# Will this change to a Trainium2 kernel pass its check?

The kernel runs 3 model parts in a row (loftr, wavlm, wan) on the 8 cores of one Trainium2 chip. It is written with Tile and Bass and kept as a source tree under src/, which a build step joins into one file. The check builds it, runs it in the instruction-level simulator with the race detector on, and compares the outputs with a reference. The source before the change passes.

## The change

~~~diff
--- a/src/common/exchange.py
+++ b/src/common/exchange.py
@@ -5,8 +5,8 @@
         incs = [cc.remote_dma_broadcast_einops(dst, src, remote_sem=got, **how) for got, (dst, src) in zip(cc.sems, pairs)]
         for got, inc, (dst, _) in zip(cc.sems, incs, pairs):
             cc.wait_inc(got, inc, acquire=[dst])
-def gather(tc, *pairs, pattern=GATHER):
-    _sends(tc, pairs, repeat=pattern)
+def gather(tc, *pairs, pattern=GATHER, stream=None):
+    _sends(tc, pairs, stream=stream, repeat=pattern)
 def scatter(tc, *pairs, pattern=SCATTER):
     _sends(tc, pairs, rearrange=pattern)
 def quiet_gather(tc, dst, src, pattern, after):
--- a/src/common/norms.py
+++ b/src/common/norms.py
@@ -3,7 +3,7 @@
 ACT = mybir.ActivationFunctionType
 def over_tiles(ap, kt):
     return ap.unsqueeze(1).to_broadcast([ap.shape[0], kt, ap.shape[-1]])
-def center_and_scale(h, *, x, xb, ready, ones, banks, c, sq, rs, out, kt, n, eps):
+def center_and_scale(h, *, x, xb, ready, ones, banks, c, sq, rs, out, kt, n, eps, fill=lambda n: None, gaps=(3, 5)):
     nc, pe, act, dve = h.nc, h.pe, h.act, h.dve
     d = float(kt * 128)
     b0, b1 = (b[:, 0:n] for b in banks)
@@ -11,6 +11,7 @@
         ready(k)
         ins = nc.tensor.matmul(b0, lhsT=ones, rhs=xb[:, k, :], start=k == 0, stop=k == kt - 1)
     summed = pe.up(ins)
+    fill(gaps[0])
     dve.wait(pe, summed)
     centred = dve.up(nc.vector.scalar_tensor_tensor(c, over_tiles(b0, kt), -1.0 / d, x, ALU.mult, ALU.add))
     act.wait(dve, centred)
@@ -19,6 +20,7 @@
     for k in range(kt):
         ins = nc.tensor.matmul(b1, lhsT=ones, rhs=sq[:, k, :], start=k == 0, stop=k == kt - 1)
     act.wait(pe, pe.up(ins))
+    fill(gaps[1])
     scale = rsqrt(h, rs, b1, 1.0 / d, eps)
     dve.wait(act, scale)
     return dve.up(nc.vector.tensor_tensor(out, c, over_tiles(rs, kt), ALU.mult))
--- a/src/common/warm.py
+++ b/src/common/warm.py
@@ -3,4 +3,9 @@
     for _ in range(count):
         ins = h.nc.tensor.matmul(bank[:, :], lhsT=k["ident"][:, :], rhs=rhs, start=True, stop=True)
     return h.pe.up(ins)
+def filler(h, k, bank):
+    def fill(count):
+        if count:
+            warm(h, k, bank, count)
+    return fill
 
--- a/src/loftr/attend.py
+++ b/src/loftr/attend.py
@@ -1,20 +1,21 @@
 from concourse import mybir
-from src.loftr.config import HEADS, KT, N, NA, PAIRS
+from src.loftr.config import KT, N, NA
 ALU, ACT = mybir.AluOpType, mybir.ActivationFunctionType
 BF16 = mybir.dt.bfloat16
-def inside(h, k, t, q):
+def inside(h, k, t):
     nc, pe, dve = h.nc, h.pe, h.dve
-    pe.wait(dve, q)
     mask = k["causal"][:, :].unsqueeze(1).to_broadcast([N, 6, N])
     for part in range(2):
         bank = h.bank[4 + part]
-        for i in range(3):
-            p = part * 3 + i
-            ins = nc.tensor.matmul(
-                bank[0:N, i * 160 : (i + 1) * 160], lhsT=t["l_kT"][:, p, :], rhs=t["l_qbd"][:, p, :, :], start=True, stop=True
-            )
+        for i in range(6):
+            head = part * 6 + i
+            for name, cols in (("l_qa", slice(0, NA)), ("l_qb", slice(NA, N))):
+                ins = nc.tensor.matmul(
+                    bank[0:N, i * N + cols.start : i * N + cols.stop], lhsT=t["l_kT"][:, head // 2, :], rhs=t[name][:, head, cols],
+                    start=True, stop=True,
+                )
         dve.wait(pe, pe.up(ins))
-        out = t["l_sm"][:, part * 6 : part * 6 + 6, :]
+        out = t["l_sm"][:, part * 6 : part * 6 + 6, 0:N]
         have = dve.up(nc.vector.tensor_tensor(out, bank[0:N, 0:480].rearrange("p (a n) -> p a n", n=N), mask, ALU.mult))
     return have
 def before(h, k, t):
@@ -33,17 +34,11 @@
         bank = h.bank[2 + part]
         for i in range(6):
             head = part * 6 + i
-            pair, hh = divmod(head, 2)
             out = bank[:, i * 65 : (i + 1) * 65]
-            nc.tensor.matmul(out[0:N], lhsT=t["l_sm"][:, head, :], rhs=t["l_v1"][:, head, :], start=True, stop=False, skip_group_check=True)
-            nc.tensor.matmul(
-                out[0:NA], lhsT=t["l_qbd"][:, pair, hh, 0:NA], rhs=t["l_pab"][:, pair * 65 : pair * 65 + 65],
-                start=False, stop=False, skip_group_check=True,
-            )
-            ins = nc.tensor.matmul(
-                out[NA:N], lhsT=t["l_qbd"][:, pair, hh, NA:N], rhs=t["l_pab"][:, 390 + pair * 65 : 390 + pair * 65 + 65],
-                start=False, stop=True, skip_group_check=True,
-            )
+            pab = t["l_pab"][:, :].rearrange("p (b k e) -> p b k e", b=2, e=65)
+            nc.tensor.matmul(out, lhsT=t["l_sm"][:, head, :], rhs=t["l_v1"][:, head, :], start=True, stop=False)
+            nc.tensor.matmul(out, lhsT=t["l_qa"][:, head, :], rhs=pab[:, 0, head // 2, :], start=False, stop=False)
+            ins = nc.tensor.matmul(out, lhsT=t["l_qb"][:, head, :], rhs=pab[:, 1, head // 2, :], start=False, stop=True)
         dve.wait(pe, pe.up(ins))
         src = bank[0:N, 0:390].rearrange("p (a e) -> p a e", e=65)
         den = t["l_rs"][0:N, part * 6 : part * 6 + 6]
--- a/src/loftr/close.py
+++ b/src/loftr/close.py
@@ -1,5 +1,6 @@
 from concourse import mybir
 from src.common import matmul, norms
+from src.common.warm import filler
 from src.loftr.config import B_M, EPS, G_M, KT, N
 ALU, ACT = mybir.AluOpType, mybir.ActivationFunctionType
 BF16 = mybir.dt.bfloat16
@@ -12,12 +13,13 @@
     x1 = dve.up(nc.vector.tensor_tensor(t["l_x1"][:, :, :], h.bank[5][:, 0:480].rearrange("p (k n) -> p k n", n=N), t["l_xT"][:, :, :], ALU.add))
     act.wait(dve, x1)
     return x1, act.up(nc.scalar.copy(t["l_x1b"][:, :, :], t["l_x1"][:, :, :]))
-def second_norm(h, k, t, x1b):
+def second_norm(h, k, t, x1b, between):
     norms.center_and_scale(
         h, x=t["l_x1"][:, :, :], xb=t["l_x1b"], ready=lambda i: i or h.pe.wait(h.act, x1b), ones=k["ones"][:, :],
         banks=(h.bank[1], h.bank[2]), c=t["l_c"][:, :, :], sq=t["l_sq"][:, :, :], rs=t["l_rs"][:, :],
-        out=t["l_n"][:, :, :], kt=KT, n=N, eps=EPS,
+        out=t["l_n"][:, :, :], kt=KT, n=N, eps=EPS, fill=filler(h, k, h.bank[3]), gaps=(3, 0),
     )
+    between()
     return norms.gain_and_bias(h, x=t["l_n"], out=t["l_h"], gain=k["vecs"][:, G_M : G_M + KT], bias=k["vecs"][:, B_M : B_M + KT], kt=KT)
 def feed_forward(h, k, t, have):
     nc, pe, act, dve = h.nc, h.pe, h.act, h.dve
--- a/src/loftr/front.py
+++ b/src/loftr/front.py
@@ -55,10 +55,9 @@
     act.wait(dve, low)
     up = act.up(nc.scalar.activation(e[:, :], e[:, :], ACT.Exp))
     dve.wait(act, up)
-    for rows, out in outs:
-        shape = dict(n=N)
-        z = bank[rows, 0:480].rearrange("p (k n) -> p k n", **shape)
-        x = e[rows, :].rearrange("p (k n) -> p k n", **shape)
+    for rows, out, cols in outs:
+        z = bank[rows, 0:480].rearrange("p (k n) -> p k n", n=N)[:, :, cols]
+        x = e[rows, :].rearrange("p (k n) -> p k n", n=N)[:, :, cols]
         ins = nc.vector.scalar_tensor_tensor(out, z, 1.0, x, ALU.add, ALU.max)
     return dve.up(ins)
 def _weights(h, s, name):
@@ -75,7 +74,7 @@
     matmul.bias_cols(nc, h.bank[3][:, 0:480], t["l_bias"][0:6, 1, :], k["pick80"], 6, N)
     keys = pe.up(matmul.weight_cols(nc, h.bank[3], t["l_wk"], hT, range(KT), 6, N, wait=_weights(h, s, "k")))
     vals = pe.up(matmul.token_rows(nc, h.bank[4:6], hT, t["l_wv"], t["l_bv"], k["ones"], KT, N, 384, wait=_weights(h, s, "v")))
-    kT = feature_map(h, h.bank[3], keys, t["l_e1"], [(slice(0, 128), t["l_kT"][:, :, :])])
+    kT = feature_map(h, h.bank[3], keys, t["l_e1"], [(slice(0, 128), t["l_kT"][:, :, :], slice(0, N))])
     act.wait(pe, vals)
     for part in range(2):
         src = h.bank[4 + part][0:N, 0:384].rearrange("p (a b) -> p a b", b=64)
@@ -85,10 +84,12 @@
     nc, pe = h.nc, h.pe
     matmul.bias_cols(nc, h.bank[6][:, 0:480], t["l_bias"][0:6, 0, :], k["pick80"], 6, N)
     qs = pe.up(matmul.weight_cols(nc, h.bank[6], t["l_wq"], t["l_h"], range(KT), 6, N))
-    return feature_map(
-        h, h.bank[6], qs, t["l_e2"],
-        [(slice(0, 64), t["l_qbd"][0:64, :, 0, :]), (slice(64, 128), t["l_qbd"][64:128, :, 1, :])],
-    )
+    outs = []
+    for half in range(2):
+        rows = slice(half * 64, half * 64 + 64)
+        for name, cols in (("l_qa", slice(0, NA)), ("l_qb", slice(NA, N))):
+            outs.append((rows, t[name][rows, half : 12 : 2, cols], cols))
+    return feature_map(h, h.bank[6], qs, t["l_e2"], outs)
 def states(h, k, t, kT, v1):
     nc, pe, act, dve = h.nc, h.pe, h.act, h.dve
     pe.wait(dve, kT)
--- a/src/loftr/layer.py
+++ b/src/loftr/layer.py
@@ -2,12 +2,15 @@
 from src.common.warm import warm
 from src.common.lanes import GELU, LN_EXP
 from src.loftr import attend, close, front
+from src.wan import crosskv
 def _names(t, *names):
     return [t["l_" + n] for n in names]
 def opening(h, s, k, t, ins):
     nc = h.nc
     with h.section("loftr_front", [*s.ring, s.small, s.rows]):
-        nc.gpsimd.memset(t["l_qbd"][:, :, :, :], 0.0)
+        nc.gpsimd.memset(t["l_qa"][:, :, :], 0.0)
+        nc.gpsimd.memset(t["l_qb"][:, :, :], 0.0)
+        nc.gpsimd.memset(t["l_sm"][:, :, 80:128], 0.0)
         zeroed = h.pool.up(nc.gpsimd.memset(t["l_v1"][:, :, :], 1.0))
         front.loads(h, s, k, t, ins)
         h.table(LN_EXP)
@@ -33,30 +36,38 @@
         h.dve.holds(*_names(t, "xT", "c", "sq", "rs", "n", "h", "kT", "e1", "v1", "send"), *used)
         h.dve.holds(*(k[n] for n in ("ident", "ones", "vecs")))
         h.act.holds(*_names(t, "c", "sq", "e1", "v1", "knat", "send", "n", "h"), k["vecs"], *used)
-        h.pool.holds(t["l_qbd"], *(k[n] for n in ("flip", "swap", "causal", "pick80", "pick64", "earlier", "every", "percore", "cols", "table", "eye")))
+        h.pool.holds(*_names(t, "qa", "qb", "sm"), *(k[n] for n in ("flip", "swap", "causal", "pick80", "pick64", "earlier", "every", "percore", "cols", "table", "eye")))
+def queries(h, k, t):
+    with h.section("loftr_queries"):
+        front.queries(h, k, t)
+        warm(h, k, h.bank[3], 4)
+        h.pe.holds(*_names(t, "wq", "h", "bias"), k["ident"], k["pick80"], h.bank[6], h.bank[3])
+        h.act.holds(t["l_e2"])
+        h.dve.holds(*_names(t, "e2", "qa", "qb"), h.bank[6])
 def inside(h, k, t):
     with h.section("loftr_inside"):
-        attend.inside(h, k, t, front.queries(h, k, t))
-        vectors.turn(h, k["vecs"], t["l_vrows"], 12, 24, k["ident"], h.bank[7])
-        warm(h, k, h.bank[3], 4)
-        h.pe.holds(*_names(t, "kT", "qbd", "vrows", "wq", "h", "bias"), k["ident"], k["pick80"], *h.bank[3:8])
-        h.act.holds(t["l_e2"])
-        h.dve.holds(*_names(t, "sm", "e2", "qbd"), k["causal"], k["vecs"], *h.bank[4:8])
+        attend.inside(h, k, t)
+        vectors.turn(h, k["vecs"], t["l_vrows"], 12, 24, k["ident"], h.bank[6])
+        h.pe.holds(*_names(t, "kT", "qa", "qb", "vrows"), k["ident"], *h.bank[4:7])
+        h.dve.holds(t["l_sm"], k["causal"], k["vecs"], *h.bank[4:7])
 def prefix(h, k, t):
     with h.section("loftr_prefix"):
         attend.before(h, k, t)
-        warm(h, k, h.bank[7], 10)
-        h.pe.holds(t["l_got"], k["earlier"], k["every"], k["ident"], *h.bank[0:2], h.bank[7])
+        h.pe.holds(t["l_got"], k["earlier"], k["every"], *h.bank[0:2])
         h.act.holds(t["l_pre"], h.bank[0])
         h.dve.holds(t["l_pre"], h.bank[1])
-def closing(h, k, t):
+def closing(h, k, t, n):
     with h.section("loftr_close"):
+        counts = []
+        banks = [h.bank[3], h.bank[4]]
         mixed = attend.mix(h, k, t)
         x1, x1b = close.project(h, k, t, mixed)
-        have = close.second_norm(h, k, t, x1b)
+        have = close.second_norm(h, k, t, x1b, lambda: counts.extend(crosskv.project(h, k, n, banks)))
         h.table(GELU)
+        crosskv.store(h, n, banks, counts)
+        h.pe.holds(n["n_memT"], n["n_wckv"], n["n_bckv"], at=counts[1])
         y = close.feed_forward(h, k, t, have)
-        h.pe.holds(*_names(t, "sm", "v1", "qbd", "pab", "mix", "mixT", "x1b", "sq", "h", "hid", "wo", "wup", "wdown", "bias"), *h.bank)
+        h.pe.holds(*_names(t, "sm", "v1", "qa", "qb", "pab", "mix", "mixT", "x1b", "sq", "h", "hid", "wo", "wup", "wdown", "bias"), *h.bank)
         h.pe.holds(*(k[n] for n in ("ident", "ones", "pick80")))
         h.dve.holds(*_names(t, "rs", "mix", "x1", "xT", "c", "sq", "n", "h", "y"), k["vecs"], *h.bank)
         h.act.holds(*_names(t, "mixT", "x1", "x1b", "c", "sq", "hid", "n", "h"), k["vecs"], *h.bank)
--- a/src/loftr/plan.py
+++ b/src/loftr/plan.py
@@ -19,14 +19,15 @@
     ("l_kT", [128, 6, 80], BF16, "AC", 9472),
     ("l_e1", [128, 480], F32, "AC", 10432),
     ("l_e2", [128, 480], F32, "AC", 12352),
-    ("l_qbd", [128, 6, 2, 80], BF16, "AC", 14272),
+    ("l_qa", [128, 12, 128], BF16, "WM", 0),
+    ("l_qb", [128, 12, 128], BF16, "WM", 3072),
     ("l_v1", [80, 12, 65], BF16, "AC", 16192),
     ("l_knat", [80, 768], BF16, "AC", 17760),
     ("l_send", [128, 780], BF16, "AC", 19296),
     ("l_got", [128, 780], BF16, "AC", 26496),
     ("l_pre", [128, 780], BF16, "AC", 28064),
     ("l_pab", [128, 780], BF16, "AC", 29632),
-    ("l_sm", [80, 12, 80], BF16, "AC", 33344),
+    ("l_sm", [80, 12, 128], BF16, "WM", 6144),
     ("l_x1", [128, 6, 80], F32, "AC", 36864),
     ("l_mix", [80, 768], BF16, "AC", 10432),
     ("l_mixT", [128, 6, 80], BF16, "AC", 12352),
--- a/src/schedule.py
+++ b/src/schedule.py
@@ -37,23 +37,22 @@
         loftr_front.later_loads(s, l, ins, ("o",))
     wavlm.zeros(h, k, w)
     exchange.scatter(tc, (l["l_got"][:, :], l["l_send"][:, :]), pattern=exchange.ROWS)
-    loftr.inside(h, k, l)
-    wan.mem_columns(h, k, n)
+    loftr.queries(h, k, l)
     with h.section("small_wavlm", [s.late]):
         wavlm_loads.small_loads(h, s.late, nc.scalar, k, w, ins)
     loftr.prefix(h, k, l)
     exchange.scatter(tc, (l["l_pab"][:, :], l["l_pre"][:, :]), pattern=exchange.ROWS)
-    wan.cross_project(h, k, n)
+    loftr.inside(h, k, l)
+    wan.mem_columns(h, k, n)
     with h.section("small_wan", [s.late]):
         wan_loads.vector_rows(h, s.late, nc.scalar, k["rows2"], ins)
     with s.block(h, "stream_wavlm", gate=l["l_pab"]):
         loftr_front.later_loads(s, l, ins, ("mup", "mdown"))
         wavlm_loads.loads(s, w, ins)
-        wan_loads.slot_columns(h, s, n, ins)
+    loftr.closing(h, k, l, n)
     exchange.quiet_gather(
         tc, n["n_kv2g"][:, :, :, :, :].rearrange("p t a r c -> p (t a) r c"), flat(n["n_kvs2"], "p t a c -> p (t a) c"),
         "R p j c -> S p j R c", l["l_pab"][:, :])
-    loftr.closing(h, k, l)
     wavlm.vector_table(h, k, w)
     wan.cond(h, k, n)
     wavlm.project(h, s, k, w, l["l_y"], l["l_y"][:, :, 0:NA])
@@ -69,39 +68,41 @@
         wan_loads.late_small(h, s.late, nc.sync, n, ins)
     exchange.gather(tc, *((flat(w[f"w_xg{c}"]), flat3(w[f"w_nb{c}"])) for c in range(2)))
     wan.modulation(h, k, n)
-    exchange.gather(tc, (n["n_modg"][:, :].rearrange("p (r c) -> p r c", r=8), n["n_msend"][:, :]))
+    exchange.gather(tc, (n["n_modg"][:, :].rearrange("p (r c) -> p r c", r=8), n["n_msend"][:, :]), stream="mod")
     exchange.quiet_gather(tc, y0_all[:, :, :], l["l_ynat"][:, :], "R p f -> S R p f", w["w_xg1"][:, :, :, :])
-    with s.block(h, "stream_cross", gate=w["w_xg1"]):
-        wan_loads.square(s, n, ins, "cq", range(0, 3))
+    with s.block(h, "stream_slots", gate=w["w_xg1"]):
+        wan_loads.slot_columns(h, s, n, ins)
+        wan_loads.square(s, n, ins, "cq", range(0, 1))
     wavlm.feed_forward(h, k, w)
     exchange.scatter(tc, *((flat(w[f"w_parts{c}"]), flat(w[f"w_part{c}"])) for c in range(2)))
     wan.spread(h, k, n)
     wan.fold(h, n, range(0, 6))
     wan.keep_warm(h, k, 8)
     with s.block(h, "stream_o", gate=w["w_parts1"]):
-        wan_loads.square(s, n, ins, "o", range(0, 3))
+        wan_loads.square(s, n, ins, "cq", range(1, 3))
     wavlm.finish(h, k, w)
     wan.input_norm(h, k, n, w)
     exchange.gather(tc, (flat(n["n_ng"]), flat3(n["n_wn"])))
     wan.rope_tables(h, k, n)
     with s.block(h, "stream_cq", gate=n["n_ng"]):
         wan_loads.square(s, n, ins, "cq", range(3, 4))
-        wan_loads.square(s, n, ins, "o", range(3, 4))
-        wan_loads.square(s, n, ins, "co", range(0, 1))
+        wan_loads.square(s, n, ins, "o", range(0, 1))
     wan.keep_warm(h, k, 8)
     wan.queries_keys(h, k, n)
     exchange.gather(tc, (n["n_sg"][:, :], n["n_srow"][:, :]), pattern="R p f -> S (R p) f")
     wan.values_rope(h, k, n)
     wan.keep_warm(h, k, 6, bank=5)
     with s.block(h, "stream_co", gate=n["n_sg"]):
-        wan_loads.square(s, n, ins, "co", range(1, 4))
+        wan_loads.square(s, n, ins, "o", range(1, 4))
+        wan_loads.square(s, n, ins, "co", range(0, 2))
     wan.self_attention(h, k, n)
     exchange.scatter(tc, (flat(n["n_recv"]), flat(n["n_send"])))
     wan.keep_warm(h, k, 10)
     wan.zeros(h, n)
     wavlm.rows_out(h, k, w)
     wan.token_stages(h, k, n, w)
-    with s.block(h, "stream_ffn"):
+    with s.block(h, "stream_ffn", gate=n["n_recv"]):
+        wan_loads.square(s, n, ins, "co", range(2, 4))
         wan_loads.feed_forward(s, n, ins)
     exchange.gather(tc, *((flat(n[f"n_hg{c}"]), flat3(n[f"n_h3{c}"])) for c in range(4)))
     exchange.quiet_gather(tc, y1_all[:, :, :], w["w_ynat"][:, :], "R p f -> S R p f", n["n_hg3"][:, :, :, :])
--- a/src/wan/crosskv.py
+++ b/src/wan/crosskv.py
@@ -19,16 +19,21 @@
         have = lane.up(copy(t["n_memT"][:, b * 4 : b * 4 + 4, :], view.rearrange("p (k r) -> p k r", r=256)))
         pe.wait(lane, have)
 def project(h, k, t, banks):
-    nc, pe, act, dve = h.nc, h.pe, h.act, h.dve
+    nc, pe = h.nc, h.pe
+    counts = []
     for tt, bank in enumerate(banks):
         out = bank[:, 0:384]
         nc.tensor.matmul(out, lhsT=k["ones"][0:1, :], rhs=t["n_bckv"][0:1, :], start=True, stop=False)
         for kk in range(12):
             ins = nc.tensor.matmul(out, lhsT=t["n_memT"][:, kk, tt * 128 : tt * 128 + 128], rhs=t["n_wckv"][:, kk, :], start=False, stop=kk == 11)
-        done = pe.up(ins)
+        counts.append(pe.up(ins))
+    return counts
+def store(h, t, banks, counts):
+    nc, act, dve = h.nc, h.act, h.dve
+    for tt, bank in enumerate(banks):
         lane, copy = (act, nc.scalar.copy) if tt else (dve, nc.vector.tensor_copy)
-        lane.wait(pe, done)
-        lane.up(copy(t["n_kvs2"][:, tt, :, :], out.rearrange("p (a c) -> p a c", a=2)))
+        lane.wait(h.pe, counts[tt])
+        lane.holds(t["n_kvs2"], at=lane.up(copy(t["n_kvs2"][:, tt, :, :], bank[:, 0:384].rearrange("p (a c) -> p a c", a=2))))
 def keys(h, k, t, banks):
     nc, pe, act, dve = h.nc, h.pe, h.act, h.dve
     vecs = k["vecs2"]
--- a/src/wan/layer.py
+++ b/src/wan/layer.py
@@ -26,12 +26,6 @@
         h.pe.holds(*_names(t, "mem", "memT"), k["ident"], *h.bank[0:3])
         h.act.holds(t["n_memT"], h.bank[1])
         h.dve.holds(t["n_memT"], h.bank[0], h.bank[2])
-def cross_project(h, k, t):
-    with h.section("wan_cross_project"):
-        crosskv.project(h, k, t, h.bank[3:5])
-        h.pe.holds(*_names(t, "memT", "wckv", "bckv"), k["ones"], *h.bank[3:5])
-        h.act.holds(t["n_kvs2"], h.bank[4])
-        h.dve.holds(t["n_kvs2"], h.bank[3])
 def cross_keys(h, k, t):
     with h.section("wan_keys"):
         crosskv.keys(h, k, t, h.bank[0:3])
--- a/src/wan/tokens.py
+++ b/src/wan/tokens.py
@@ -1,6 +1,7 @@
 import math
 from concourse import mybir
 from src.common import attend, matmul, norms
+from src.common.warm import filler
 from src.wan.config import D, EPS, GATE1, KT, N, SCALE, SCALE2, SHIFT2
 ALU, ACT = mybir.AluOpType, mybir.ActivationFunctionType
 def tiles(bank, n=N):
@@ -107,7 +108,7 @@
     norms.center_and_scale(
         h, x=t["n_x3"][:, :, :], xb=t["n_x3b"], ready=lambda i: i % 6 or h.pe.wait(h.act, x3b[i // 6]), ones=k["ones"][:, :],
         banks=(h.bank[6], h.bank[7]), c=t["n_c"][:, :, :], sq=t["n_sq"][:, :, :], rs=t["n_rs"][:, :],
-        out=t["n_n"][:, :, :], kt=KT, n=N, eps=EPS,
+        out=t["n_n"][:, :, :], kt=KT, n=N, eps=EPS, fill=filler(h, k, h.bank[5]), gaps=(5, 8),
     )
     return norms.gain_and_bias(
         h, x=t["n_n"], out=None, gain=t["n_mods"][:, SCALE2 : SCALE2 + 12], bias=t["n_mods"][:, SHIFT2 : SHIFT2 + 12], kt=KT,
--- a/src/wavlm/close.py
+++ b/src/wavlm/close.py
@@ -1,5 +1,6 @@
 from concourse import mybir
 from src.common import ffn, matmul, norms
+from src.common.warm import filler
 from src.wavlm.config import B_A, B_M, EPS, G_A, G_M, KT, N
 ALU = mybir.AluOpType
 BF16 = mybir.dt.bfloat16
@@ -7,7 +8,7 @@
     norms.center_and_scale(
         h, x=t[x][:, :, :], xb=t[xb], ready=lambda i: i or h.pe.wait(h.act, count), ones=k["ones"][:, :],
         banks=(h.bank[6], h.bank[7]), c=t["w_c"][:, :, :], sq=t["w_sq"][:, :, :], rs=t["w_rs"][:, :],
-        out=t["w_c"][:, :, :], kt=KT, n=N, eps=EPS,
+        out=t["w_c"][:, :, :], kt=KT, n=N, eps=EPS, fill=filler(h, k, h.bank[2]),
     )
     return norms.gain_and_bias(h, x=t["w_c"], out=t[out], gain=k["vecs2"][:, gain : gain + KT], bias=k["vecs2"][:, bias : bias + KT], kt=KT)
 def project(h, k, t, x):
~~~

## Review

src/schedule.py gives the order of sections, streams, gathers and scatters around the moved calls loftr.inside, loftr.closing and the quiet gather of n_kvs2. Which blocks stand before and after each moved line?

~~~text
$ cat -n src/schedule.py | sed -n '1,80p'
1	from src.common import consts, exchange
2	from src.common.arena import Arena, BF16
3	from src.common.lanes import Hands, Lane
4	from src.common.stream import Stream
5	from src.loftr import front as loftr_front
6	from src.loftr import layer as loftr
7	from src.loftr import plan as loftr_plan
8	from src.loftr.config import NA, NB
9	from src.wan import layer as wan
10	from src.wan import loads as wan_loads
11	from src.wan import plan as wan_plan
12	from src.wavlm import layer as wavlm
13	from src.wavlm import plan as wavlm_plan
14	from src.wavlm import qkv as wavlm_loads
15	def flat(t, pattern="p a b c -> p a (b c)"):
16	    return t[:, :, :, :].rearrange(pattern)
17	def flat3(t):
18	    return t[:, :, :].rearrange("p a b -> p (a b)")
19	def run(tc, ins, outs):
20	    nc = tc.nc
21	    arena = Arena(nc)
22	    h = Hands(tc)
23	    s = Stream(tc)
24	    s.small, s.rows, s.late, s.v = (Lane(tc, None, n) for n in ("small", "rows", "late", "v"))
25	    k = arena.plan(consts.ROWS)
26	    l, w, n = arena.plan(loftr_plan.ROWS), arena.plan(wavlm_plan.ROWS), arena.plan(wan_plan.ROWS)
27	    ins = {name: v[:] for name, v in ins.items()}
28	    ins["table"] = nc.inline_tensor(consts.table_data(), name="table_in")[:, :]
29	    ins["percore"] = nc.inline_tensor(consts.per_core_data().reshape(8 * 128, consts.PER_CORE), name="percore_in")[:, :]
30	    y0_all = nc.dram_tensor("y0_all", [8, 80, 768], BF16)
31	    y1_all = nc.dram_tensor("y1_all", [8, 64, 768], BF16)
32	    loftr.opening(h, s, k, l, ins)
33	    with s.block(h, "stream_loftr", small=s.late):
34	        wan_loads.mem_rows(s, n, ins)
35	        wan_loads.cross_columns(s, n, ins)
36	        wan_loads.bias_rows(s.late, nc.sync, n, ins)
37	        loftr_front.later_loads(s, l, ins, ("o",))
38	    wavlm.zeros(h, k, w)
39	    exchange.scatter(tc, (l["l_got"][:, :], l["l_send"][:, :]), pattern=exchange.ROWS)
40	    loftr.inside(h, k, l)
41	    wan.mem_columns(h, k, n)
42	    with h.section("small_wavlm", [s.late]):
43	        wavlm_loads.small_loads(h, s.late, nc.scalar, k, w, ins)
44	    loftr.prefix(h, k, l)
45	    exchange.scatter(tc, (l["l_pab"][:, :], l["l_pre"][:, :]), pattern=exchange.ROWS)
46	    wan.cross_project(h, k, n)
47	    with h.section("small_wan", [s.late]):
48	        wan_loads.vector_rows(h, s.late, nc.scalar, k["rows2"], ins)
49	    with s.block(h, "stream_wavlm", gate=l["l_pab"]):
50	        loftr_front.later_loads(s, l, ins, ("mup", "mdown"))
51	        wavlm_loads.loads(s, w, ins)
52	        wan_loads.slot_columns(h, s, n, ins)
53	    exchange.quiet_gather(
54	        tc, n["n_kv2g"][:, :, :, :, :].rearrange("p t a r c -> p (t a) r c"), flat(n["n_kvs2"], "p t a c -> p (t a) c"),
55	        "R p j c -> S p j R c", l["l_pab"][:, :])
56	    loftr.closing(h, k, l)
57	    wavlm.vector_table(h, k, w)
58	    wan.cond(h, k, n)
59	    wavlm.project(h, s, k, w, l["l_y"], l["l_y"][:, :, 0:NA])
60	    exchange.gather(tc, (flat(w["w_kg"]), flat3(w["w_ks"])), (w["w_vg"][:, :, :], w["w_vs"][:, :]))
61	    loftr.rows_out(h, k, l)
62	    wan.cross_keys(h, k, n)
63	    wan.keep_warm(h, k, 8)
64	    wavlm.attention(h, s, k, w, l["l_y"], l["l_y"][:, :, 0:NA])
65	    with s.block(h, "stream_mod", gate=w["w_vg"], small=s.late):
66	        wan_loads.mod_columns(s, n, ins, 0)
67	        wan_loads.mod_columns(s, n, ins, 1)
68	        wavlm_loads.ffn_loads(s, w, ins)
69	        wan_loads.late_small(h, s.late, nc.sync, n, ins)
70	    exchange.gather(tc, *((flat(w[f"w_xg{c}"]), flat3(w[f"w_nb{c}"])) for c in range(2)))
71	    wan.modulation(h, k, n)
72	    exchange.gather(tc, (n["n_modg"][:, :].rearrange("p (r c) -> p r c", r=8), n["n_msend"][:, :]))
73	    exchange.quiet_gather(tc, y0_all[:, :, :], l["l_ynat"][:, :], "R p f -> S R p f", w["w_xg1"][:, :, :, :])
74	    with s.block(h, "stream_cross", gate=w["w_xg1"]):
75	        wan_loads.square(s, n, ins, "cq", range(0, 3))
76	    wavlm.feed_forward(h, k, w)
77	    exchange.scatter(tc, *((flat(w[f"w_parts{c}"]), flat(w[f"w_part{c}"])) for c in range(2)))
78	    wan.spread(h, k, n)
79	    wan.fold(h, n, range(0, 6))
80	    wan.keep_warm(h, k, 8)
~~~

The lines show cross_project at line 46 and mem_columns at line 41, both before closing at line 56, and slot_columns in stream_wavlm at line 52. Which tiles of wan lie in region WM at offsets 0 to 9215, where l_qa, l_qb and l_sm would move, and where do n_memT and n_wckv lie?

~~~text
$ cat -n src/wan/plan.py | sed -n '1,80p'
1	from src.common.arena import BF16, F32
2	ROWS = [
3	    ("n_wmod", [128, 12, 1152], BF16, "W1", 36864),
4	    *((f"n_wo{q}", [128, 3, 1536], BF16, "W1", 9216 * q) for q in range(4)),
5	    *((f"n_wcq{q}", [128, 3, 1536], BF16, "W1", 36864 + 9216 * q) for q in range(4)),
6	    *((f"n_wco{q}", [128, 3, 1536], BF16, "W2", 9216 * q) for q in range(4)),
7	    ("n_wup", [128, 12, 560], BF16, "W1", 0),
8	    ("n_wdown", [112, 5, 1536], BF16, "W1", 13440),
9	    *((f"n_hg{c}", [128, 8, 3, 64], BF16, "W1", 36864 + 3072 * c) for c in range(4)),
10	    *((f"n_part{c}", [128, 8, 3, 64], BF16, "W1", 49152 + 3072 * c) for c in range(4)),
11	    *((f"n_parts{c}", [128, 8, 3, 64], BF16, "W1", 61440 + 3072 * c) for c in range(4)),
12	    ("n_raw", [128, 12, 3, 256], BF16, "W1", 0),
13	    ("n_wckv", [128, 12, 384], BF16, "WM", 18432),
14	    ("n_wf", [128, 6, 6, 128], BF16, "WF", 0),
15	    ("n_mem", [128, 2, 1536], BF16, "W2", 36864),
16	    ("n_memT", [128, 12, 256], BF16, "W2", 27648),
17	    ("n_junk", [128, 1536], BF16, "W1", 66048),
18	    ("n_junk32", [128, 2, 3, 128], F32, "W2", 30720),
19	    ("n_kvs2", [128, 2, 2, 192], BF16, "AC", 31232),
20	    ("n_kv2g", [128, 2, 2, 8, 192], BF16, "WM", 0),
21	    ("n_k2T", [128, 12, 256], BF16, "WM", 12288),
22	    ("n_modg", [128, 72], F32, "CK", 15456),
23	    ("n_mods", [128, 72], F32, "CK", 15744),
24	    ("n_sc", [128, 12], BF16, "CK", 16032),
25	    ("n_mod0", [128, 12], BF16, "CK", 16064),
26	    ("n_bslot", [128, 8], F32, "CK", 16096),
27	    ("n_btmp", [128, 6], F32, "CK", 16320),
28	    ("n_msend", [128, 9], F32, "CK", 16160),
29	    ("n_gg", [128, 12], F32, "CK", 16224),
30	    ("n_r2", [128, 2], F32, "CK", 16288),
31	    ("n_bias", [12, 4, 128], BF16, "CK", 7264),
32	    ("n_bckv", [1, 384], BF16, "CK", 5152),
33	    ("n_wn", [128, 6, 64], BF16, "AC", 29888),
34	    ("n_ng", [128, 8, 6, 64], BF16, "W2", 18432),
35	    ("n_csn", [128, 12, 64], BF16, "W1", 64512),
36	    ("n_dup", [128, 12, 128], BF16, "W2", 24576),
37	    ("n_cs", [128, 2, 768], BF16, "WM", 24576),
38	    ("n_kq", [128, 1792], BF16, "AC", 0),
39	    ("n_rot", [128, 1792], BF16, "AC", 3584),
40	    ("n_sqr", [128, 2, 512], BF16, "AC", 7168),
41	    ("n_t1", [128, 2, 512], BF16, "AC", 9216),
42	    ("n_t2", [128, 2, 512], BF16, "AC", 33472),
43	    ("n_rk", [128, 512], F32, "AC", 11264),
44	    ("n_p", [128, 3, 512], BF16, "AC", 13312),
45	    ("n_v", [128, 4, 256], BF16, "AC", 16384),
46	    ("n_pT", [128, 4, 768], BF16, "WM", 18432),
47	    ("n_srow", [1, 1024], BF16, "AC", 25280),
48	    ("n_sg", [8, 1024], BF16, "AC", 31424),
49	    ("n_neg", [128, 6], F32, "AC", 23296),
50	    ("n_tot", [128, 6], F32, "AC", 23328),
51	    ("n_rq", [128, 6], F32, "AC", 23360),
52	    ("n_send", [128, 8, 2, 64], BF16, "AC", 18432),
53	    ("n_recv", [128, 8, 2, 64], BF16, "AC", 20480),
54	    ("n_mixB", [128, 4, 64], BF16, "AC", 22784),
55	    ("n_x2", [128, 12, 64], F32, "W2", 36864),
56	    ("n_x2b", [128, 12, 64], BF16, "W2", 39936),
57	    ("n_x3", [128, 12, 64], F32, "W2", 41472),
58	    ("n_x3b", [128, 12, 64], BF16, "W2", 44544),
59	    ("n_q2p", [128, 6, 4, 64], BF16, "AC", 0),
60	    ("n_p2", [128, 6, 256], BF16, "AC", 3072),
61	    ("n_pT2", [128, 12, 128], BF16, "AC", 6144),
62	    ("n_cmix", [128, 12, 64], BF16, "AC", 9216),
63	    ("n_c", [128, 12, 64], F32, "AC", 10752),
64	    ("n_sq", [128, 12, 64], BF16, "AC", 13824),
65	    ("n_n", [128, 12, 64], BF16, "AC", 15360),
66	    *((f"n_h3{c}", [128, 3, 64], BF16, "AC", 16896 + 384 * c) for c in range(4)),
67	    ("n_rs", [128, 64], F32, "AC", 22528),
68	    ("n_hid", [112, 5, 512], BF16, "WM", 18432),
69	    ("n_y", [128, 12, 64], BF16, "AC", 0),
70	    ("n_ynat", [128, 768], BF16, "AC", 3072),
71	    ("n_yall", [128, 8, 768], BF16, "WM", 0),
72	]
~~~

The two files answer: n_kv2g at WM 0 to 12287 (2x2x8x192x2 bytes) covers the new l_qa, l_qb and l_sm at WM 0 to 9215; closing, which stands after stream_wavlm, now holds the projection that reads n_memT at W2 27648. Does a wavlm tile overlap those bytes in src/wavlm/plan.py?

~~~text
$ cat -n src/wavlm/plan.py | sed -n '1,80p'
1	from src.common.arena import BF16, F32
2	ROWS = [
3	    ("w_wk", [128, 6, 768], BF16, "W2", 0),
4	    ("w_wv", [128, 6, 768], BF16, "W2", 9216),
5	    ("w_wq", [128, 6, 768], BF16, "W2", 18432),
6	    ("w_wo", [128, 6, 768], BF16, "W2", 27648),
7	    ("w_wup", [128, 6, 384], BF16, "W2", 36864),
8	    ("w_wdown", [128, 3, 768], BF16, "W2", 41472),
9	    ("w_bias", [6, 5, 128], BF16, "CK", 10336),
10	    ("w_bv", [1, 768], BF16, "CK", 11616),
11	    ("w_mixT", [128, 6, 64], BF16, "CK", 13152),
12	    ("w_vs", [64, 768], BF16, "CK", 13920),
13	    ("w_pos", [128, 6, 256], BF16, "WF", 0),
14	    ("w_qbd", [128, 6, 2, 64], BF16, "WF", 3072),
15	    ("w_vn", [128, 2, 768], BF16, "WF", 4608),
16	    ("w_vg", [64, 8, 768], BF16, "AC", 0),
17	    ("w_kg", [128, 8, 6, 64], BF16, "AC", 12288),
18	    ("w_ks", [128, 6, 64], BF16, "AC", 18432),
19	    ("w_neg", [128, 6], F32, "AC", 19200),
20	    ("w_sum", [128, 6], F32, "AC", 19232),
21	    ("w_x1", [128, 6, 64], F32, "AC", 19456),
22	    ("w_x1b", [128, 6, 64], BF16, "AC", 20992),
23	    ("w_rs", [128, 64], F32, "AC", 21760),
24	    ("w_sq", [128, 6, 64], BF16, "AC", 22016),
25	    ("w_p", [128, 6, 256], BF16, "AC", 25280),
26	    ("w_pT", [128, 12, 128], BF16, "AC", 28352),
27	    ("w_c", [128, 6, 64], F32, "AC", 31424),
28	    ("w_n", [128, 6, 64], F32, "AC", 32960),
29	    *((f"w_nb{c}", [128, 3, 64], BF16, "AC", 34496 + 384 * c) for c in range(2)),
30	    ("w_hid", [128, 3, 512], BF16, "AC", 35264),
31	    *((f"w_xg{c}", [128, 8, 3, 64], BF16, "W2", 3072 * c) for c in range(2)),
32	    *((f"w_part{c}", [128, 8, 3, 64], BF16, "W2", 6144 + 3072 * c) for c in range(2)),
33	    *((f"w_parts{c}", [128, 8, 3, 64], BF16, "W2", 12288 + 3072 * c) for c in range(2)),
34	    ("w_x2", [128, 6, 64], F32, "AC", 25280),
35	    ("w_x2b", [128, 6, 64], BF16, "AC", 26816),
36	    ("w_y", [128, 6, 64], BF16, "AC", 27584),
37	    ("w_ynat", [64, 768], BF16, "AC", 28352),
38	]
~~~

Yes: src/wavlm/plan.py places w_wo at W2 27648 with 9216 bytes, over n_memT at W2 27648 with 6144, and w_wup at 36864 over n_mem. Which load in the tree writes w_wo, and does stream_wavlm at schedule line 51 contain it?

~~~text
$ grep -rnE 'w_wo|"o"|halves\(|_loads\(|def loads|w_mem|memT' src
src/wan/tokens.py:20:def halves(wait, counts):
src/wan/tokens.py:31:        h, banks=h.bank[2:4], w=quarters(t, "o"), x=mix, bias=t["n_bias"][:, 0, :], pick=k["pick64"],
src/wan/tokens.py:45:        ready=halves(lambda c: pe.wait(act, c), x2b))
src/wan/tokens.py:97:        ready=halves(lambda c: pe.wait(*c), cmix))
src/wan/layer.py:26:        h.pe.holds(*_names(t, "mem", "memT"), k["ident"], *h.bank[0:3])
src/wan/layer.py:27:        h.act.holds(t["n_memT"], h.bank[1])
src/wan/layer.py:28:        h.dve.holds(t["n_memT"], h.bank[0], h.bank[2])
src/wan/layer.py:32:        h.pe.holds(*_names(t, "memT", "wckv", "bckv"), k["ones"], *h.bank[3:5])
src/wan/crosskv.py:19:        have = lane.up(copy(t["n_memT"][:, b * 4 : b * 4 + 4, :], view.rearrange("p (k r) -> p k r", r=256)))
src/wan/crosskv.py:27:            ins = nc.tensor.matmul(out, lhsT=t["n_memT"][:, kk, tt * 128 : tt * 128 + 128], rhs=t["n_wckv"][:, kk, :], start=False, stop=kk == 11)
src/wan/plan.py:16:    ("n_memT", [128, 12, 256], BF16, "W2", 27648),
src/wan/loads.py:25:    s.halves(("n", "mem"), t["n_mem"], ins["wan_mem"], parts=1)
src/wavlm/close.py:19:    done = pe.up(matmul.weight_cols(nc, bank, t["w_wo"], t["w_mixT"], range(KT), 6, N))
src/wavlm/plan.py:6:    ("w_wo", [128, 6, 768], BF16, "W2", 27648),
src/wavlm/qkv.py:6:def loads(s, t, ins):
src/wavlm/qkv.py:7:    for name in ("k", "v", "q", "o"):
src/wavlm/qkv.py:8:        s.halves(("w", name), t["w_w" + name], ins["wavlm_w_" + name], parts=1)
src/wavlm/qkv.py:9:def ffn_loads(s, t, ins):
src/wavlm/qkv.py:11:        s.halves(("w", name), t["w_w" + name], ins["wavlm_w_" + name], parts=1)
src/wavlm/qkv.py:12:def small_loads(h, lane, engine, k, t, ins):
src/schedule.py:37:        loftr_front.later_loads(s, l, ins, ("o",))
src/schedule.py:43:        wavlm_loads.small_loads(h, s.late, nc.scalar, k, w, ins)
src/schedule.py:50:        loftr_front.later_loads(s, l, ins, ("mup", "mdown"))
src/schedule.py:68:        wavlm_loads.ffn_loads(s, w, ins)
src/schedule.py:82:        wan_loads.square(s, n, ins, "o", range(0, 3))
src/schedule.py:89:        wan_loads.square(s, n, ins, "o", range(3, 4))
src/common/stream.py:27:    def halves(self, key, dst, w, parts=2):
src/loftr/front.py:6:def loads(h, s, k, t, ins):
src/loftr/front.py:17:        s.halves(("l", name), t["l_w" + name], ins["loftr_w_" + name])
src/loftr/front.py:29:def later_loads(s, t, ins, names):
src/loftr/front.py:31:        s.halves(("l", name), t["l_w" + name.lstrip("m")], ins["loftr_w_" + name])
~~~

Yes: src/wavlm/qkv.py lines 7 and 8 load w_wo, schedule line 51 calls that in stream_wavlm, ahead of the moved closing that reads n_memT. The lib and docs decide whether that is ordered, refused or read as foreign memory. Where do they speak of overlapping tensors placed by address?

~~~text
$ grep -rnE 'overlap|alloc_sbuf_tensor_at|stale|overwritten|another tensor|clobber' docs
(library or docs, not printed)
~~~

The docs grep pointed to docs/trainium-docs/programming-models/02-tile.md lines 154 to 160, where aliases placed by address and the done lists of sections are described. Those lines may tell how a late read of n_memT meets the w_wo load. What does that page say of a read whose bytes an alias wrote, and of body edges?

~~~text
$ cat -n docs/trainium-docs/programming-models/02-tile.md | sed -n '136,205p'
(library or docs, not printed)
~~~

Page 02-tile.md line 154 says that, outside a done= body and at its edges, Tile orders accesses to tensors that alloc_sbuf_tensor_at placed on shared bytes under different names like overlapping accesses to one tensor. So the late n_memT read likely waits behind the w_wo load and meets its bytes. What does lib/concourse raise when a read finds bytes killed or owned by another tensor?

~~~text
$ grep -rnE 'overlap.?kill|uninitiali[sz]ed|stale read|not live|killed by|dead (buffer|tensor|bytes)|no longer (live|owns)|reads? .*(overwritten|unwritten)' lib/concourse
(library or docs, not printed)
~~~

That grep pointed to lib/concourse/bass_interp_rust.pyi lines 453 to 465, where a default check raises on unwritten bytes or those of another tensor; whether an alias placed by address counts as another tensor is open. What does the stub say around those lines about who owns bytes?

~~~text
$ cat -n lib/concourse/bass_interp_rust.pyi | sed -n '435,475p'
(library or docs, not printed)
~~~

Lines 461 to 463 of that stub say that by default a read of unwritten bytes, or of another tensor's, raises; they do not mention aliases, but a read of n_memT over w_wo bytes likely raises. Other hazards could stop the build or run sooner: banks 3 and 4 in closing. Who uses those banks in src/loftr/close.py before and after the moved projection?

~~~text
$ cat -n src/loftr/close.py | sed -n '1,60p'
1	from concourse import mybir
2	from src.common import matmul, norms
3	from src.loftr.config import B_M, EPS, G_M, KT, N
4	ALU, ACT = mybir.AluOpType, mybir.ActivationFunctionType
5	BF16 = mybir.dt.bfloat16
6	def project(h, k, t, mixed):
7	    nc, pe, act, dve = h.nc, h.pe, h.act, h.dve
8	    matmul.bias_cols(nc, h.bank[5][:, 0:480], t["l_bias"][0:6, 2, :], k["pick80"], 6, N)
9	    pe.wait(act, mixed)
10	    done = pe.up(matmul.weight_cols(nc, h.bank[5], t["l_wo"], t["l_mixT"], range(KT), 6, N))
11	    dve.wait(pe, done)
12	    x1 = dve.up(nc.vector.tensor_tensor(t["l_x1"][:, :, :], h.bank[5][:, 0:480].rearrange("p (k n) -> p k n", n=N), t["l_xT"][:, :, :], ALU.add))
13	    act.wait(dve, x1)
14	    return x1, act.up(nc.scalar.copy(t["l_x1b"][:, :, :], t["l_x1"][:, :, :]))
15	def second_norm(h, k, t, x1b):
16	    norms.center_and_scale(
17	        h, x=t["l_x1"][:, :, :], xb=t["l_x1b"], ready=lambda i: i or h.pe.wait(h.act, x1b), ones=k["ones"][:, :],
18	        banks=(h.bank[1], h.bank[2]), c=t["l_c"][:, :, :], sq=t["l_sq"][:, :, :], rs=t["l_rs"][:, :],
19	        out=t["l_n"][:, :, :], kt=KT, n=N, eps=EPS,
20	    )
21	    return norms.gain_and_bias(h, x=t["l_n"], out=t["l_h"], gain=k["vecs"][:, G_M : G_M + KT], bias=k["vecs"][:, B_M : B_M + KT], kt=KT)
22	def feed_forward(h, k, t, have):
23	    nc, pe, act, dve = h.nc, h.pe, h.act, h.dve
24	    for lane, count in have:
25	        pe.wait(lane, count)
26	    hid = []
27	    for part in range(2):
28	        bank = h.bank[6 + part]
29	        matmul.bias_cols(nc, bank[:, 0:480], t["l_bias"][0:12, 4, :], k["pick80"], 6, N, first=part * 6)
30	        done = pe.up(matmul.weight_cols(nc, bank, t["l_wup"], t["l_h"], range(KT), 6, N, first=part * 6))
31	        act.wait(pe, done)
32	        hid.append(act.up(nc.scalar.activation(
33	            t["l_hid"][:, part * 6 : part * 6 + 6, :], bank[:, 0:480].rearrange("p (k n) -> p k n", n=N), ACT.Gelu_apprx_tanh)))
34	    matmul.bias_cols(nc, h.bank[0][:, 0:480], t["l_bias"][0:6, 3, :], k["pick80"], 6, N)
35	    for part in range(2):
36	        pe.wait(act, hid[part])
37	        ins = matmul.weight_cols(nc, h.bank[0], t["l_wdown"], t["l_hid"], range(6 * part, 6 * part + 6), 6, N, last=part == 1)
38	    done = pe.up(ins)
39	    dve.wait(pe, done)
40	    return dve.up(nc.vector.tensor_tensor(
41	        t["l_y"][:, :, :], h.bank[0][:, 0:480].rearrange("p (k n) -> p k n", n=N), t["l_x1"][:, :, :], ALU.add))
42	def token_major(h, k, t):
43	    nc, pe, act = h.nc, h.pe, h.act
44	    view = h.bank[1][0:N, 0:384].bitcast(BF16)
45	    for i in range(KT):
46	        ins = nc.tensor.transpose(view[:, i * 128 : (i + 1) * 128], t["l_y"][:, i, :], k["ident"][:, :])
47	    act.wait(pe, pe.up(ins))
48	    return act.up(nc.scalar.copy(t["l_ynat"][:, :], view))
~~~

The lines show banks 5, 1, 2, 6, 7 and 0 in close.py, none of them 3 or 4. Bank 3 is also filled by the new filler and by mix in src/loftr/attend.py. What waits separate the reads of banks 2 and 3 in mix from later writes on PE?

~~~text
$ cat -n src/loftr/attend.py | sed -n '1,70p'
1	from concourse import mybir
2	from src.loftr.config import HEADS, KT, N, NA, PAIRS
3	ALU, ACT = mybir.AluOpType, mybir.ActivationFunctionType
4	BF16 = mybir.dt.bfloat16
5	def inside(h, k, t, q):
6	    nc, pe, dve = h.nc, h.pe, h.dve
7	    pe.wait(dve, q)
8	    mask = k["causal"][:, :].unsqueeze(1).to_broadcast([N, 6, N])
9	    for part in range(2):
10	        bank = h.bank[4 + part]
11	        for i in range(3):
12	            p = part * 3 + i
13	            ins = nc.tensor.matmul(
14	                bank[0:N, i * 160 : (i + 1) * 160], lhsT=t["l_kT"][:, p, :], rhs=t["l_qbd"][:, p, :, :], start=True, stop=True
15	            )
16	        dve.wait(pe, pe.up(ins))
17	        out = t["l_sm"][:, part * 6 : part * 6 + 6, :]
18	        have = dve.up(nc.vector.tensor_tensor(out, bank[0:N, 0:480].rearrange("p (a n) -> p a n", n=N), mask, ALU.mult))
19	    return have
20	def before(h, k, t):
21	    nc, pe, act, dve = h.nc, h.pe, h.act, h.dve
22	    got, pre = t["l_got"], t["l_pre"]
23	    a = pe.up(nc.tensor.matmul(h.bank[0][:, 0:390], lhsT=k["earlier"][:, :], rhs=got[:, 0:390], start=True, stop=True))
24	    nc.tensor.matmul(h.bank[1][:, 0:390], lhsT=k["every"][:, :], rhs=got[:, 0:390], start=True, stop=False)
25	    b = pe.up(nc.tensor.matmul(h.bank[1][:, 0:390], lhsT=k["earlier"][:, :], rhs=got[:, 390:780], start=False, stop=True))
26	    act.wait(pe, a)
27	    act.up(nc.scalar.copy(pre[:, 0:390], h.bank[0][:, 0:390]))
28	    dve.wait(pe, b)
29	    dve.up(nc.vector.tensor_copy(pre[:, 390:780], h.bank[1][:, 0:390]))
30	def mix(h, k, t):
31	    nc, pe, act, dve = h.nc, h.pe, h.act, h.dve
32	    for part in range(2):
33	        bank = h.bank[2 + part]
34	        for i in range(6):
35	            head = part * 6 + i
36	            pair, hh = divmod(head, 2)
37	            out = bank[:, i * 65 : (i + 1) * 65]
38	            nc.tensor.matmul(out[0:N], lhsT=t["l_sm"][:, head, :], rhs=t["l_v1"][:, head, :], start=True, stop=False, skip_group_check=True)
39	            nc.tensor.matmul(
40	                out[0:NA], lhsT=t["l_qbd"][:, pair, hh, 0:NA], rhs=t["l_pab"][:, pair * 65 : pair * 65 + 65],
41	                start=False, stop=False, skip_group_check=True,
42	            )
43	            ins = nc.tensor.matmul(
44	                out[NA:N], lhsT=t["l_qbd"][:, pair, hh, NA:N], rhs=t["l_pab"][:, 390 + pair * 65 : 390 + pair * 65 + 65],
45	                start=False, stop=True, skip_group_check=True,
46	            )
47	        dve.wait(pe, pe.up(ins))
48	        src = bank[0:N, 0:390].rearrange("p (a e) -> p a e", e=65)
49	        den = t["l_rs"][0:N, part * 6 : part * 6 + 6]
50	        dve.then(nc.vector.tensor_scalar(den, src[:, :, 64], 1e-6, None, ALU.add))
51	        dve.then(nc.vector.reciprocal(den, den))
52	        out = t["l_mix"][:, part * 384 : part * 384 + 384].rearrange("p (a e) -> p a e", e=64)
53	        have = dve.up(nc.vector.tensor_tensor(out, src[:, :, 0:64], den.unsqueeze(2).to_broadcast([N, 6, 64]), ALU.mult))
54	    pe.wait(dve, have)
55	    view = h.bank[4][:, 0:240].bitcast(BF16)
56	    for i in range(KT):
57	        ins = nc.tensor.transpose(view[:, i * N : (i + 1) * N], t["l_mix"][:, i * 128 : (i + 1) * 128], k["ident"][0:N, 0:N])
58	    act.wait(pe, pe.up(ins))
59	    return act.up(nc.scalar.copy(t["l_mixT"][:, :, :], view.rearrange("p (k n) -> p k n", n=N)))
~~~

Line 54 makes PE wait for both DVE reads of banks 2 and 3, and close.py line 9 waits for the ACT copy of bank 4, so those two bank hazards close. The change also loads co parts 2 and 3 in stream_ffn, after token_stages. Where does the tree read the n_wco parts, in token_stages or later?

~~~text
$ grep -rnE 'quarters|def token_stages|tokens\.|wco|"co"|"cq"' src
src/wan/tokens.py:8:def quarters(t, name):
src/wan/tokens.py:31:        h, banks=h.bank[2:4], w=quarters(t, "o"), x=mix, bias=t["n_bias"][:, 0, :], pick=k["pick64"],
src/wan/tokens.py:44:        h, banks=banks, w=quarters(t, "cq"), x=t["n_x2b"], bias=t["n_bias"][:, 1, :], pick=k["pick64"],
src/wan/tokens.py:96:        h, banks=h.bank[2:4], w=quarters(t, "co"), x=t["n_cmix"], bias=t["n_bias"][:, 2, :], pick=k["pick64"],
src/wan/layer.py:92:def token_stages(h, k, t, w):
src/wan/layer.py:94:        x2b = tokens.output(h, k, t, w["w_y"][:, :, :])
src/wan/layer.py:95:        q = tokens.queries(h, k, t, x2b)
src/wan/layer.py:96:        cmix = tokens.cross(h, k, t, q)
src/wan/layer.py:97:        x3b = tokens.cross_output(h, k, t, cmix)
src/wan/layer.py:98:        tokens.second_norm(h, k, t, x3b)
src/wan/layer.py:100:        h.pe.holds(*_names(t, "mixB", "bias", "x2b", "sq", "q2p", "k2T", "p2", "pT2", "kv2g", "cmix", "wco0", "wco1", "wco2", "wco3", "x3b"))
src/wan/plan.py:6:    *((f"n_wco{q}", [128, 3, 1536], BF16, "W2", 9216 * q) for q in range(4)),
src/schedule.py:75:        wan_loads.square(s, n, ins, "cq", range(0, 3))
src/schedule.py:88:        wan_loads.square(s, n, ins, "cq", range(3, 4))
src/schedule.py:90:        wan_loads.square(s, n, ins, "co", range(0, 1))
src/schedule.py:97:        wan_loads.square(s, n, ins, "co", range(1, 4))
~~~

The lines show token_stages holding n_wco0 to n_wco3 at src/wan/layer.py line 100 and reading them at tokens.py line 96, before the changed stream_ffn loads parts 2 and 3: a second read too early. The n_memT read stays as the heaviest risk. Does the run of the changed kernel stop on that read?

## Verdict

1. The change moves the projection from wan.cross_project, which stood before stream_wavlm, into loftr.closing, which stands after it.
2. n_memT lies at W2 27648 for 12*256*2 = 6144 bytes (wan/plan.py 16). w_wo lies at W2 27648 for 6*768*2 = 9216 bytes (wavlm/plan.py 6). qkv.py 7-8 loads w_wo in stream_wavlm. Before, program order put the n_memT reads first. Now the load comes first, so the matmul likely waits for w_wo and then reads its bytes. By default the simulator raises on a read of another tensor's bytes. This risk weighs most and likely fires.
3. Parts co 2 and 3 now load in stream_ffn after token_stages, whose section reads quarters "co" (tokens.py 96, layer.py 100). This is a second bad read.
4. The tiles l_qa, l_qb and l_sm share WM 0-9215 with n_kv2g. The gather now follows closing, so Tile's alias order likely guards this; its entry handshake was not read.
5. Banks 2 and 3: attend.py 54 makes PE wait for the DVE reads. Bank 4: close.py 9 waits for the ACT copy. close.py's feed_forward uses banks 6, 7 and 0.

Forecast: bad read.

## The check

~~~text
tile_stack_loftr_wavlm_wan.py: 37 modules, 1887 lines
E   concourse.bass_interp.WorkerFailure: Worker process crashed during simulation: 1 (exit code 1), 2 (exit code 1), 3 (exit code 1), 4 (exit code 1), 5 (exit code 1), 6 (exit code 1), 7 (exit code 1), 8 (exit code 1)
E   Worker 1 raised RuntimeError: Attempt to read data for sbuf tensor timed_kernel/n_memT_215 (id: 128) accessed memory that's potentially conflicting with
E     - timed_kernel/w_wo_148 (debug: Some(OpDebugInfo(OpDebugInfoData { op_name: None, tensorizer_id: None, filename: Some("tile_stack_loftr_wavlm_wan.py"), lineno: Some(25), bass_funcname: Some("common_arena__Arena.place"), kernel_name: Some("test_tile_stack_loftr_wavlm_wan:timed_kernel"), 
E    [len(self.mem_ids) = 186]
E   caused by RuntimeError: in instruction I-841: OpDebugInfo(OpDebugInfoData { op_name: None, tensorizer_id: None, filename: Some("tile_stack_loftr_wavlm_wan.py"), lineno: Some(597), bass_funcname: Some("wan_crosskv__project"), kernel_name: Some("test_tile_stack_loftr_wavlm_wan:timed_kernel"), 
E   (The other workers' errors are in this exception's `raised`, and on stderr.)
1 failed
~~~

## Finding the cause

The run answers yes: worker 1's read of n_memT met w_wo in crosskv.project, as n_memT and w_wo share W2 27648; the other workers' errors are not printed. The second early read, co parts 2 and 3, is not in this output. Where do token_stages and the stream_ffn block now stand in src/schedule.py?

~~~text
$ cat -n src/schedule.py | sed -n '38,112p'
38	    wavlm.zeros(h, k, w)
39	    exchange.scatter(tc, (l["l_got"][:, :], l["l_send"][:, :]), pattern=exchange.ROWS)
40	    loftr.queries(h, k, l)
41	    with h.section("small_wavlm", [s.late]):
42	        wavlm_loads.small_loads(h, s.late, nc.scalar, k, w, ins)
43	    loftr.prefix(h, k, l)
44	    exchange.scatter(tc, (l["l_pab"][:, :], l["l_pre"][:, :]), pattern=exchange.ROWS)
45	    loftr.inside(h, k, l)
46	    wan.mem_columns(h, k, n)
47	    with h.section("small_wan", [s.late]):
48	        wan_loads.vector_rows(h, s.late, nc.scalar, k["rows2"], ins)
49	    with s.block(h, "stream_wavlm", gate=l["l_pab"]):
50	        loftr_front.later_loads(s, l, ins, ("mup", "mdown"))
51	        wavlm_loads.loads(s, w, ins)
52	    loftr.closing(h, k, l, n)
53	    exchange.quiet_gather(
54	        tc, n["n_kv2g"][:, :, :, :, :].rearrange("p t a r c -> p (t a) r c"), flat(n["n_kvs2"], "p t a c -> p (t a) c"),
55	        "R p j c -> S p j R c", l["l_pab"][:, :])
56	    wavlm.vector_table(h, k, w)
57	    wan.cond(h, k, n)
58	    wavlm.project(h, s, k, w, l["l_y"], l["l_y"][:, :, 0:NA])
59	    exchange.gather(tc, (flat(w["w_kg"]), flat3(w["w_ks"])), (w["w_vg"][:, :, :], w["w_vs"][:, :]))
60	    loftr.rows_out(h, k, l)
61	    wan.cross_keys(h, k, n)
62	    wan.keep_warm(h, k, 8)
63	    wavlm.attention(h, s, k, w, l["l_y"], l["l_y"][:, :, 0:NA])
64	    with s.block(h, "stream_mod", gate=w["w_vg"], small=s.late):
65	        wan_loads.mod_columns(s, n, ins, 0)
66	        wan_loads.mod_columns(s, n, ins, 1)
67	        wavlm_loads.ffn_loads(s, w, ins)
68	        wan_loads.late_small(h, s.late, nc.sync, n, ins)
69	    exchange.gather(tc, *((flat(w[f"w_xg{c}"]), flat3(w[f"w_nb{c}"])) for c in range(2)))
70	    wan.modulation(h, k, n)
71	    exchange.gather(tc, (n["n_modg"][:, :].rearrange("p (r c) -> p r c", r=8), n["n_msend"][:, :]), stream="mod")
72	    exchange.quiet_gather(tc, y0_all[:, :, :], l["l_ynat"][:, :], "R p f -> S R p f", w["w_xg1"][:, :, :, :])
73	    with s.block(h, "stream_slots", gate=w["w_xg1"]):
74	        wan_loads.slot_columns(h, s, n, ins)
75	        wan_loads.square(s, n, ins, "cq", range(0, 1))
76	    wavlm.feed_forward(h, k, w)
77	    exchange.scatter(tc, *((flat(w[f"w_parts{c}"]), flat(w[f"w_part{c}"])) for c in range(2)))
78	    wan.spread(h, k, n)
79	    wan.fold(h, n, range(0, 6))
80	    wan.keep_warm(h, k, 8)
81	    with s.block(h, "stream_o", gate=w["w_parts1"]):
82	        wan_loads.square(s, n, ins, "cq", range(1, 3))
83	    wavlm.finish(h, k, w)
84	    wan.input_norm(h, k, n, w)
85	    exchange.gather(tc, (flat(n["n_ng"]), flat3(n["n_wn"])))
86	    wan.rope_tables(h, k, n)
87	    with s.block(h, "stream_cq", gate=n["n_ng"]):
88	        wan_loads.square(s, n, ins, "cq", range(3, 4))
89	        wan_loads.square(s, n, ins, "o", range(0, 1))
90	    wan.keep_warm(h, k, 8)
91	    wan.queries_keys(h, k, n)
92	    exchange.gather(tc, (n["n_sg"][:, :], n["n_srow"][:, :]), pattern="R p f -> S (R p) f")
93	    wan.values_rope(h, k, n)
94	    wan.keep_warm(h, k, 6, bank=5)
95	    with s.block(h, "stream_co", gate=n["n_sg"]):
96	        wan_loads.square(s, n, ins, "o", range(1, 4))
97	        wan_loads.square(s, n, ins, "co", range(0, 2))
98	    wan.self_attention(h, k, n)
99	    exchange.scatter(tc, (flat(n["n_recv"]), flat(n["n_send"])))
100	    wan.keep_warm(h, k, 10)
101	    wan.zeros(h, n)
102	    wavlm.rows_out(h, k, w)
103	    wan.token_stages(h, k, n, w)
104	    with s.block(h, "stream_ffn", gate=n["n_recv"]):
105	        wan_loads.square(s, n, ins, "co", range(2, 4))
106	        wan_loads.feed_forward(s, n, ins)
107	    exchange.gather(tc, *((flat(n[f"n_hg{c}"]), flat3(n[f"n_h3{c}"])) for c in range(4)))
108	    exchange.quiet_gather(tc, y1_all[:, :, :], w["w_ynat"][:, :], "R p f -> S R p f", n["n_hg3"][:, :, :, :])
109	    wan.keep_warm(h, k, 10)
110	    wan.feed_forward(h, k, n)
111	    exchange.scatter(tc, *((flat(n[f"n_parts{c}"]), flat(n[f"n_part{c}"])) for c in range(4)))
112	    y0 = outs[0]
~~~

Line 103 has token_stages before line 105 loads co parts 2 and 3, so that early read remains behind this failure. A free place for n_memT until closing is wanted: WM 12288 is shared with n_k2T, written by cross_keys at line 61. Which other tiles lie in WM, rows2 among them?

~~~text
$ grep -rnE '"WM"|"rows2"|"table", \[|"WF"' src
src/wan/plan.py:13:    ("n_wckv", [128, 12, 384], BF16, "WM", 18432),
src/wan/plan.py:14:    ("n_wf", [128, 6, 6, 128], BF16, "WF", 0),
src/wan/plan.py:20:    ("n_kv2g", [128, 2, 2, 8, 192], BF16, "WM", 0),
src/wan/plan.py:21:    ("n_k2T", [128, 12, 256], BF16, "WM", 12288),
src/wan/plan.py:37:    ("n_cs", [128, 2, 768], BF16, "WM", 24576),
src/wan/plan.py:46:    ("n_pT", [128, 4, 768], BF16, "WM", 18432),
src/wan/plan.py:68:    ("n_hid", [112, 5, 512], BF16, "WM", 18432),
src/wan/plan.py:71:    ("n_yall", [128, 8, 768], BF16, "WM", 0),
src/wavlm/layer.py:16:        vectors.turn(h, k["vecs2"], k["rows2"], 0, ROWS_USED, k["ident"], h.bank[7])
src/wavlm/layer.py:17:        h.pe.holds(k["rows2"], k["ident"], h.bank[7])
src/wavlm/layer.py:21:        h.nc.gpsimd.memset(k["rows2"][:, :], 0.0)
src/wavlm/layer.py:23:        h.pool.holds(t["w_qbd"], k["rows2"])
src/wavlm/plan.py:13:    ("w_pos", [128, 6, 256], BF16, "WF", 0),
src/wavlm/plan.py:14:    ("w_qbd", [128, 6, 2, 64], BF16, "WF", 3072),
src/wavlm/plan.py:15:    ("w_vn", [128, 2, 768], BF16, "WF", 4608),
src/wavlm/qkv.py:26:        up(k["rows2"][row : row + vec.shape[0], :], vec)
src/wavlm/qkv.py:27:    lane.holds(t["w_bias"], t["w_pos"], t["w_bv"], k["rows2"])
src/schedule.py:48:        wan_loads.vector_rows(h, s.late, nc.scalar, k["rows2"], ins)
src/common/consts.py:22:    ("rows2", [128, 128], BF16, "WF", 7680),
src/common/consts.py:24:    ("table", [128, TABLE - 128], F32, "AC", 20864),
src/loftr/plan.py:22:    ("l_qa", [128, 12, 128], BF16, "WM", 0),
src/loftr/plan.py:23:    ("l_qb", [128, 12, 128], BF16, "WM", 3072),
src/loftr/plan.py:30:    ("l_sm", [80, 12, 128], BF16, "WM", 6144),
~~~

The WM lines answer: n_pT, n_hid, n_cs and n_wckv start at 18432 or later, n_yall is at 0, l_sm ends at 9216, and rows2 is in WF, so n_memT fits at WM 12288. The norm filler in src/wavlm/close.py writes bank 2. Who else uses bank 2 there?

~~~text
$ cat -n src/wavlm/close.py | sed -n '1,50p'
1	from concourse import mybir
2	from src.common import ffn, matmul, norms
3	from src.common.warm import filler
4	from src.wavlm.config import B_A, B_M, EPS, G_A, G_M, KT, N
5	ALU = mybir.AluOpType
6	BF16 = mybir.dt.bfloat16
7	def _norm(h, k, t, x, xb, count, gain, bias, out):
8	    norms.center_and_scale(
9	        h, x=t[x][:, :, :], xb=t[xb], ready=lambda i: i or h.pe.wait(h.act, count), ones=k["ones"][:, :],
10	        banks=(h.bank[6], h.bank[7]), c=t["w_c"][:, :, :], sq=t["w_sq"][:, :, :], rs=t["w_rs"][:, :],
11	        out=t["w_c"][:, :, :], kt=KT, n=N, eps=EPS, fill=filler(h, k, h.bank[2]),
12	    )
13	    return norms.gain_and_bias(h, x=t["w_c"], out=t[out], gain=k["vecs2"][:, gain : gain + KT], bias=k["vecs2"][:, bias : bias + KT], kt=KT)
14	def project(h, k, t, x):
15	    nc, pe, act, dve = h.nc, h.pe, h.act, h.dve
16	    bank = h.bank[2]
17	    matmul.bias_cols(nc, bank[:, 0:384], t["w_bias"][:, 3, :], k["pick64"], 6, N)
18	    pe.wait(act, act.n)
19	    pe.wait(dve, dve.n)
20	    done = pe.up(matmul.weight_cols(nc, bank, t["w_wo"], t["w_mixT"], range(KT), 6, N))
21	    dve.wait(pe, done)
22	    x1 = dve.up(nc.vector.tensor_tensor(t["w_x1"][:, :, :], bank[:, 0:384].rearrange("p (k n) -> p k n", n=N), x, ALU.add))
23	    act.wait(dve, x1)
24	    x1b = act.up(nc.scalar.copy(t["w_x1b"][:, :, :], t["w_x1"][:, :, :]))
25	    have = _norm(h, k, t, "w_x1", "w_x1b", x1b, G_A, B_A, "w_n")
26	    act.wait(*have[0])
27	    act.wait(*have[1])
28	    for c in range(2):
29	        act.holds(t[f"w_nb{c}"], at=act.up(nc.scalar.copy(t[f"w_nb{c}"][:, :, :], t["w_n"][:, 3 * c : 3 * c + 3, :])))
30	def finish(h, k, t):
31	    nc, pe, act, dve = h.nc, h.pe, h.act, h.dve
32	    bank = h.bank[2]
33	    (done,) = ffn.fold(h, k, parts=[t["w_parts0"], t["w_parts1"]], bias=t["w_bias"][:, 4, :], banks=[bank])
34	    dve.wait(pe, done)
35	    x2 = dve.up(nc.vector.tensor_tensor(
36	        t["w_x2"][:, :, :], bank[:, 0:384].rearrange("p (k n) -> p k n", n=N), t["w_n"][:, :, :], ALU.add))
37	    act.wait(dve, x2)
38	    x2b = act.up(nc.scalar.copy(t["w_x2b"][:, :, :], t["w_x2"][:, :, :]))
39	    _norm(h, k, t, "w_x2", "w_x2b", x2b, G_M, B_M, "w_y")
40	def token_major(h, k, t):
41	    nc, pe, act = h.nc, h.pe, h.act
42	    view = h.bank[3][0:N, 0:384].bitcast(BF16)
43	    for i in range(KT):
44	        ins = nc.tensor.transpose(view[:, i * 128 : (i + 1) * 128], t["w_y"][:, i, :], k["ident"][:, :])
45	    act.wait(pe, pe.up(ins))
46	    act.up(nc.scalar.copy(t["w_ynat"][:, :], view))
~~~

Banks of the wavlm sections are listed in src/wavlm/layer.py.

~~~text
$ cat -n src/wavlm/layer.py | sed -n '1,75p'
1	from src.common import ffn, vectors
2	from src.common.lanes import GELU, LN_EXP
3	from src.wan.config import ROWS_USED
4	from src.wavlm import attend, close, qkv
5	from src.wavlm.config import B_UP, FF_TILES, KT
6	def _names(t, *names):
7	    return [t["w_" + n] for n in names]
8	def project(h, s, k, t, src, view):
9	    with h.section("wavlm_qkv"):
10	        qkv.project(h, s, k, t, view)
11	        h.pe.holds(src, *_names(t, "wk", "wv", "wq", "bias", "bv"), k["pick64"], k["ones"], *h.bank[2:6])
12	        h.act.holds(t["w_qbd"], *h.bank[2:6])
13	        h.dve.holds(t["w_qbd"], *h.bank[2:6])
14	def vector_table(h, k, t):
15	    with h.section("vectors"):
16	        vectors.turn(h, k["vecs2"], k["rows2"], 0, ROWS_USED, k["ident"], h.bank[7])
17	        h.pe.holds(k["rows2"], k["ident"], h.bank[7])
18	        h.dve.holds(k["vecs2"], h.bank[7])
19	def zeros(h, k, t):
20	    with h.section("wavlm_zeros"):
21	        h.nc.gpsimd.memset(k["rows2"][:, :], 0.0)
22	        h.pool.up(h.nc.gpsimd.memset(t["w_qbd"][:, :, :, :], 0.0))
23	        h.pool.holds(t["w_qbd"], k["rows2"])
24	def attention(h, s, k, t, src, view):
25	    with h.section("wavlm_attend", [s.v]):
26	        used = [*h.bank[0:5], *h.bank[6:8]]
27	        attend.window_attention(h, s, k, t)
28	        close.project(h, k, t, view)
29	        h.table(GELU)
30	        h.pe.holds(*_names(t, "kg", "qbd", "pos", "p", "vn", "pT", "mixT", "wo", "bias", "x1b", "sq"), *used)
31	        h.pe.holds(*(k[n] for n in ("ident", "flip", "pick64", "ones")))
32	        h.act.holds(*_names(t, "p", "pT", "neg", "sum", "mixT", "x1", "x1b", "c", "sq", "rs", "n"), k["vecs2"], *used)
33	        h.dve.holds(*_names(t, "p", "pT", "neg", "sum", "vn", "mixT", "x1", "c", "rs", "n"), src, k["vecs2"], *used)
34	def feed_forward(h, k, t):
35	    with h.section("wavlm_ffn"):
36	        bias = k["vecs2"][:, B_UP : B_UP + FF_TILES]
37	        x = _names(t, "xg0", "xg1")
38	        have = ffn.up(h, x=x, w=t["w_wup"], bias=bias, hid=t["w_hid"], tiles=FF_TILES, rows=128, banks=h.bank)
39	        h.table(LN_EXP)
40	        ffn.down(h, hid=t["w_hid"], w=t["w_wdown"], part=_names(t, "part0", "part1"), tiles=FF_TILES, rows=128, banks=h.bank, have=have, reuse=FF_TILES)
41	        h.pe.holds(*x, *_names(t, "wup", "wdown", "hid"), *h.bank)
42	        h.act.holds(t["w_hid"], k["vecs2"], *h.bank)
43	        h.dve.holds(*h.bank)
44	def finish(h, k, t):
45	    with h.section("wavlm_finish"):
46	        used = [h.bank[2], *h.bank[6:8]]
47	        close.finish(h, k, t)
48	        h.pe.holds(*_names(t, "parts0", "parts1", "bias", "x2b", "sq"), k["pick64"], k["ident"], k["ones"], *used)
49	        h.dve.holds(*_names(t, "x2", "n", "c", "rs", "y"), k["vecs2"], *used)
50	        h.act.holds(*_names(t, "x2", "x2b", "c", "sq", "rs", "y"), k["vecs2"], *used)
51	def rows_out(h, k, t):
52	    with h.section("wavlm_rows"):
53	        close.token_major(h, k, t)
54	        h.pe.holds(t["w_y"], k["ident"], h.bank[3])
55	        h.act.holds(t["w_ynat"], h.bank[3])
~~~

The co reads stand in src/wan/tokens.py.

~~~text
$ cat -n src/wan/tokens.py | sed -n '1,60p'
1	import math
2	from concourse import mybir
3	from src.common import attend, matmul, norms
4	from src.common.warm import filler
5	from src.wan.config import D, EPS, GATE1, KT, N, SCALE, SCALE2, SHIFT2
6	ALU, ACT = mybir.AluOpType, mybir.ActivationFunctionType
7	def tiles(bank, n=N):
8	    return bank[:, 0 : 6 * n].rearrange("p (k n) -> p k n", n=n)
9	def quarters(t, name):
10	    return lambda k: t[f"n_w{name}{k // 3}"][:, k % 3, :]
11	def gated(h, t, *, banks, done, gate, base, out):
12	    nc, dve = h.nc, h.dve
13	    counts = []
14	    for b, bank in enumerate(banks):
15	        cols = slice(6 * b, 6 * b + 6)
16	        dve.wait(h.pe, done[b])
17	        dve.then(nc.vector.tensor_tensor(
18	            t[out][:, cols, :], tiles(bank), t["n_mods"][:, gate + 6 * b : gate + 6 * b + 6].unsqueeze(2).to_broadcast([128, 6, N]), ALU.mult))
19	        counts.append(dve.up(nc.vector.tensor_tensor(t[out][:, cols, :], t[out][:, cols, :], base(b), ALU.add)))
20	    return counts
21	def halves(wait, counts):
22	    return [lambda c=c: wait(c) for c in counts]
23	def output(h, k, t, y):
24	    nc, pe, act, dve = h.nc, h.pe, h.act, h.dve
25	    recv = t["n_recv"]
26	    pairs = recv[:, :, :, :].rearrange("p (j e) a n -> p j e a n", e=2)
27	    mixB = dve.up(nc.vector.tensor_tensor(t["n_mixB"][:, :, :], pairs[:, :, 0, 1, :], pairs[:, :, 1, 1, :], ALU.add))
28	    def mix(head):
29	        j, i = divmod(head, 3)
30	        return t["n_mixB"][:, j, :] if i == 1 else recv[:, 2 * j + i // 2, 0, :]
31	    done = matmul.square(
32	        h, banks=h.bank[2:4], w=quarters(t, "o"), x=mix, bias=t["n_bias"][:, 0, :], pick=k["pick64"],
33	        ready=[lambda: pe.wait(dve, mixB), lambda: None])
34	    pe.holds(*(t[f"n_wo{q}"] for q in range(4)), t["n_recv"], at=done[1])
35	    x2 = gated(h, t, banks=h.bank[2:4], done=done, gate=GATE1, base=lambda b: y, out="n_x2")
36	    counts = []
37	    for b in range(2):
38	        act.wait(dve, x2[b])
39	        counts.append(act.up(nc.scalar.copy(t["n_x2b"][:, 6 * b : 6 * b + 6, :], t["n_x2"][:, 6 * b : 6 * b + 6, :])))
40	    return counts
41	def queries(h, k, t, x2b):
42	    nc, pe, act, dve = h.nc, h.pe, h.act, h.dve
43	    banks = h.bank[5:7]
44	    done = matmul.square(
45	        h, banks=banks, w=quarters(t, "cq"), x=t["n_x2b"], bias=t["n_bias"][:, 1, :], pick=k["pick64"],
46	        ready=halves(lambda c: pe.wait(act, c), x2b))
47	    pe.holds(*(t[f"n_wcq{q}"] for q in range(4)), at=done[1])
48	    total = h.bank[7][:, 0:N]
49	    for b, bank in enumerate(banks):
50	        act.wait(pe, done[b])
51	        sq = act.up(nc.scalar.activation(t["n_sq"][:, 6 * b : 6 * b + 6, :], tiles(bank), ACT.Square))
52	        pe.wait(act, sq)
53	        for i in range(6):
54	            kk = 6 * b + i
55	            ins = nc.tensor.matmul(total, lhsT=k["ones"][:, :], rhs=t["n_sq"][:, kk, :], start=kk == 0, stop=kk == KT - 1)
56	    act.wait(pe, pe.up(ins))
57	    scale = norms.rsqrt(h, t["n_rs"][:, :], total, 1.0 / D, EPS, factor=math.log(SCALE))
58	    dve.wait(act, scale)
59	    rs = t["n_rs"][:, :].unsqueeze(1).unsqueeze(1).to_broadcast([128, 3, 2, N])
60	    for b, bank in enumerate(banks):
~~~

In src/wavlm/close.py, _norm's filler writes bank 2 behind the wait on the ACT copy of x1b or x2b (lines 23 to 24 or 37 to 38), after the DVE read of bank 2, so that hazard closes. Does the check pass once n_memT leaves the bytes of w_wo and co parts 2 and 3 load before token_stages?

The message names a read of n_memT in crosskv.project that found bytes of w_wo. Both lie at W2 27648: n_memT takes 12*256*2 = 6144 bytes, w_wo takes 6*768*2 = 9216. The change calls crosskv.project inside loftr.closing (schedule.py 52), behind stream_wavlm (line 49), whose wavlm_loads.loads fills w_wo. Before, cross_project stood ahead of that block. WM 12288 to 18431 stays free until cross_keys writes n_k2T at line 61, so n_memT fits there. A second fault, not in this output, lies at lines 103 to 105: token_stages reads co parts 2 and 3 before stream_ffn loads them. The patch moves those two loads ahead of token_stages, with the n_recv gate.

~~~diff
--- a/src/schedule.py
+++ b/src/schedule.py
@@ -100,9 +100,10 @@
     wan.keep_warm(h, k, 10)
     wan.zeros(h, n)
     wavlm.rows_out(h, k, w)
+    with s.block(h, "stream_co_rest", gate=n["n_recv"]):
+        wan_loads.square(s, n, ins, "co", range(2, 4))
     wan.token_stages(h, k, n, w)
-    with s.block(h, "stream_ffn", gate=n["n_recv"]):
-        wan_loads.square(s, n, ins, "co", range(2, 4))
+    with s.block(h, "stream_ffn"):
         wan_loads.feed_forward(s, n, ins)
     exchange.gather(tc, *((flat(n[f"n_hg{c}"]), flat3(n[f"n_h3{c}"])) for c in range(4)))
     exchange.quiet_gather(tc, y1_all[:, :, :], w["w_ynat"][:, :], "R p f -> S R p f", n["n_hg3"][:, :, :, :])
--- a/src/wan/plan.py
+++ b/src/wan/plan.py
@@ -13,7 +13,7 @@
     ("n_wckv", [128, 12, 384], BF16, "WM", 18432),
     ("n_wf", [128, 6, 6, 128], BF16, "WF", 0),
     ("n_mem", [128, 2, 1536], BF16, "W2", 36864),
-    ("n_memT", [128, 12, 256], BF16, "W2", 27648),
+    ("n_memT", [128, 12, 256], BF16, "WM", 12288),
     ("n_junk", [128, 1536], BF16, "W1", 66048),
     ("n_junk32", [128, 2, 3, 128], F32, "W2", 30720),
     ("n_kvs2", [128, 2, 2, 192], BF16, "AC", 31232),
~~~

The check likely passes. The projection reads n_memT through bytes that nothing else writes until cross_keys, and token_stages reads co parts 2 and 3 after their loads. A remaining risk is the unread part of the collective code for the stream "mod".

~~~text
tile_stack_loftr_wavlm_wan.py: 37 modules, 1888 lines
Relative error of output 0 in the simulator: 3.018e-03
Relative error of output 1 in the simulator: 8.437e-03
Relative error of output 2 in the simulator: 8.072e-03
1 passed
~~~

The fix was run again with one part left out at a time (lines of the changed kernel):
- src/schedule.py:103: needed; without it: E   concourse.bass_interp.WorkerFailure: Worker process crashed during simulation: 1 (exit code 1), 2 (exit code 1), 3 (exit code 1), 4 (exit code 1), 5 (exit code 1), 6 (exit code 1), 7 (exit code 1)
- src/schedule.py:104: not needed, the check passes without it.
- src/wan/plan.py:16: needed; without it: E   concourse.bass_interp.WorkerFailure: Worker process crashed during simulation: 1 (exit code 1), 2 (exit code 1), 3 (exit code 1), 4 (exit code 1), 5 (exit code 1), 6 (exit code 1), 7 (exit code 1)

What is left of the fix, which passes:

~~~diff
--- a/src/schedule.py
+++ b/src/schedule.py
@@ -100,6 +100,8 @@
     wan.keep_warm(h, k, 10)
     wan.zeros(h, n)
     wavlm.rows_out(h, k, w)
+    with s.block(h, "stream_co_rest", gate=n["n_recv"]):
+        wan_loads.square(s, n, ins, "co", range(2, 4))
     wan.token_stages(h, k, n, w)
     with s.block(h, "stream_ffn", gate=n["n_recv"]):
         wan_loads.square(s, n, ins, "co", range(2, 4))
--- a/src/wan/plan.py
+++ b/src/wan/plan.py
@@ -13,7 +13,7 @@
     ("n_wckv", [128, 12, 384], BF16, "WM", 18432),
     ("n_wf", [128, 6, 6, 128], BF16, "WF", 0),
     ("n_mem", [128, 2, 1536], BF16, "W2", 36864),
-    ("n_memT", [128, 12, 256], BF16, "W2", 27648),
+    ("n_memT", [128, 12, 256], BF16, "WM", 12288),
     ("n_junk", [128, 1536], BF16, "W1", 66048),
     ("n_junk32", [128, 2, 3, 128], F32, "W2", 30720),
     ("n_kvs2", [128, 2, 2, 192], BF16, "AC", 31232),
~~~

## Why

The change calls crosskv.project inside loftr.closing, which src/schedule.py places after stream_wavlm. That block loads w_wo onto W2 27648, where n_memT also lay, so project met bytes of w_wo; the first run's message names n_memT, w_wo and project. The change also placed the loads of co parts 2 and 3 after token_stages, whose section reads them. With either the n_memT move or the early co loads left out, the check failed with crashed workers; those shortened outputs name no tile, so they do not isolate the second read's error. Here the matmul's read of n_memT failed behind the load of w_wo onto the same bytes, and held where it stood ahead of that load, and also behind it once n_memT lay on other bytes, at WM 12288.

Read before the verdict: src/schedule.py:1-80, src/wan/plan.py:1-80, src/wavlm/plan.py:1-80, docs/trainium-docs/programming-models/02-tile.md:136-205, lib/concourse/bass_interp_rust.pyi:435-475, src/loftr/close.py:1-60, src/loftr/attend.py:1-70.
